# Will this change to a Trainium2 kernel pass its check?

The kernel runs 3 model parts in a row (beit, dsv2, gptneo) on the 8 cores of one Trainium2 chip. It is written with Tile and Bass and kept as a source tree under src/, which a build step joins into one file. The check builds it, runs it in the instruction-level simulator with the race detector on, and compares the outputs with a reference. The source before the change passes.

## The change

~~~diff
--- a/src/beit/attention.py
+++ b/src/beit/attention.py
@@ -18,7 +18,7 @@
         softmax.rows(env, p[:], s[:])
         for r in range(TT):
             nc.tensor.transpose(turned[:, h, r, :], p[:, r * 128 : (r + 1) * 128], env.k["eye"])
-        env.evac.copy(pT[:, h], turned[:, h])
+        nc.scalar.copy(pT[:, h], turned[:, h])
     mix = env.ps.take(SMALL, (128,))
     for h in range(HEADS):
         lanes = slice(h * DH, (h + 1) * DH)
--- a/src/common/consts.py
+++ b/src/common/consts.py
@@ -1,8 +1,8 @@
 from src.common.arena import Buf
 from src.common.types import ALU, AX, BF, F32, P
-COLS = {"eye": P, "flip": P, "turn": P, "mask": P, "ones": P, "fold": 16}
+COLS = {"eye": P, "flip": P, "turn": P, "mask": P, "ones": P, "fold": 16, "twin": P, "twin_turn": P}
 NEVER = -(2.0**100)
-BUFS = [Buf("const.all", (sum(COLS.values()),), BF, "start", "end"), Buf("const.wide", (P + 1,), F32, "start", "neo.attention"), Buf("const.power", (16,), F32, "start", "end")]
+BUFS = [Buf("const.all", (sum(COLS.values()),), BF, "start", "end"), Buf("const.wide", (P + 1,), F32, "start", "neo.attention")]
 class Consts:
     def __init__(self, nc, arena):
         self.all, self.start, at = arena["const.all"], {}, 0
@@ -17,11 +17,12 @@
         nc.gpsimd.memset(self["ones"], 1.0)
         for c in range(0, P, 32):
             nc.gpsimd.tensor_copy(self["turn"][:, c : c + 32], self["eye"][:, c ^ 32 : (c ^ 32) + 32])
+        for n, half in (("twin", 64), ("twin_turn", 64)):
+            for c in (0, half):
+                nc.gpsimd.tensor_copy(self[n][:, c : c + half], self["turn" if n == "twin_turn" else "eye"][:, :half])
         wide = arena["const.wide"]
         nc.gpsimd.tensor_copy(wide[:, :P], self["eye"])
         nc.gpsimd.memset(wide[:, P:], 1.0)
-        self.power = arena["const.power"]
-        nc.gpsimd.memset(self.power[:], -0.5)
         self.eye32, self.ones32 = wide[:, :P], wide[:, P:]
         with nc.allow_low_precision("sums of one 1 and zeros"):
             nc.vector.tensor_reduce(self["fold"], self["eye"].rearrange("p (r t) -> p t r", t=16), axis=AX.X, op=ALU.add)
--- a/src/common/norms.py
+++ b/src/common/norms.py
@@ -2,9 +2,10 @@
 from src.common.matmul import accumulate
 from src.common.types import ACT, ALU, BF, F32
 CHUNK = 512
-def rsqrt(env, v, n):
-    out = env.small.tile([128, n], F32, name="rsqrt")
-    env.nc.gpsimd.tensor_tensor(out[:], v, env.k.power[:, :n], ALU.pow)
+def rsqrt(env, v, shape, scale=1.0, eps=0.0):
+    out = env.small.tile([128, *shape], F32, name="rsqrt")
+    env.nc.scalar.activation(out[:], v, ACT.Ln, bias=eps, scale=scale)
+    env.nc.scalar.activation(out[:], out[:], ACT.Exp, scale=-0.5)
     return out
 def rows_mean_rstd(env, tiles, width, eps):
     nc, n = env.nc, width // CHUNK
@@ -14,9 +15,7 @@
         for c in range(n):
             nc.vector.bn_stats(out=parts[:, c, :], in_=x[:, c * CHUNK : (c + 1) * CHUNK])
         nc.vector.bn_aggr(out=both[:, i, :], in_=parts[:])
-    v = env.small.tile([128, len(tiles)], F32, name="var")
-    nc.vector.tensor_scalar(v[:], both[:, :, 1], eps, None, ALU.add)
-    r = rsqrt(env, v[:], len(tiles))
+    r = rsqrt(env, both[:, :, 1], (len(tiles),), eps=eps)
     return [(both[:, i, 0:1], r[:, i : i + 1]) for i in range(len(tiles))]
 def column_sums(env, x):
     _, blocks, n = x.shape
@@ -27,12 +26,10 @@
     sq = env.small.tile([128, *x.shape[1:]], BF, name="squares")
     env.nc.scalar.activation(sq[:], x, ACT.Square)
     return sq[:]
+def load_tables(env):
+    env.nc.scalar.preload_act_table_set("natural_log_exp_and_others")
 def columns_rms(env, x, count, eps):
-    n = x.shape[2]
-    ps = column_sums(env, squares(env, x))
-    v = env.small.tile([128, n], F32, name="meansq")
-    env.nc.vector.tensor_scalar(v[:], ps[:], 1.0 / count, eps, ALU.mult, ALU.add)
-    return rsqrt(env, v[:], n)
+    return rsqrt(env, column_sums(env, squares(env, x))[:], x.shape[2:], 1.0 / count, eps)
 def columns_layer_norm(env, out, x, bf, count, eps, gain, bias):
     nc, (_, blocks, n) = env.nc, x.shape
     over = lambda t: t[:].unsqueeze(1).to_broadcast([128, blocks, n])
--- a/src/dsv2/config.py
+++ b/src/dsv2/config.py
@@ -2,7 +2,6 @@
 T, D, HALF = 384, 2048, 1024
 HEADS, NOPE, ROPE, DV, LORA = 2, 128, 64, 128, 512
 QW, KVW, LIFTW = HEADS * (NOPE + ROPE), LORA + ROPE, HEADS * (NOPE + DV)
-KVX = LORA + 4 * ROPE
 EXPERT, SHARED = 704, 176
 HID = EXPERT + SHARED
 TT, KH, KT, KL, MT = T // 128, HALF // 128, D // 128, LORA // 128, 7
--- a/src/dsv2/fold.py
+++ b/src/dsv2/fold.py
@@ -1,31 +1,16 @@
 from src.common.banks import TURN
 from src.common.types import ALU, BF
-from src.dsv2.config import HEADS, KH, LORA, NOPE, OWN, ROPE, T, TT
+from src.dsv2.config import HEADS, KH, NOPE, OWN, ROPE, T, TT
 def run(env):
     nc, sb = env.nc, env.sb
-    env.vec.turn("dsv2")
-    add = lambda out, lo, hi: nc.gpsimd.tensor_tensor(out, lo, hi, ALU.add)
-    twice = lambda ap, n: ap.unsqueeze(1).to_broadcast([128, 2, n])
-    raw, out = sb["dsv2.w_kv"], sb["dsv2.wf_kv"]
-    for j in range(KH):
-        lo, hi = scaled(env, raw, j)
-        add(out[:, j, :LORA], lo[:, :LORA], hi[:, :LORA])
-        key, swapped = (out[:, j, c : c + 2 * ROPE].rearrange("p (h c) -> p h c", h=2) for c in (LORA, LORA + 2 * ROPE))
-        add(key, twice(lo[:, LORA:], ROPE), twice(hi[:, LORA:], ROPE))
-        for c in (0, 32):
-            other = slice(LORA + 32 - c, LORA + 64 - c)
-            add(swapped[:, :, c : c + 32], twice(lo[:, other], 32), twice(hi[:, other], 32))
     raw, out = sb["dsv2.w_q"], sb["dsv2.wf_q"]
     for j in range(KH):
-        lo, hi = (half.rearrange("p (h c) -> p h c", h=HEADS) for half in scaled(env, raw, j))
+        nc.scalar.mul(raw[:, 1, j, :], raw[:, 1, j, :], env.vec("dsv2.g_a", KH + j))
+        lo, hi = (raw[:, half, j, :].rearrange("p (h c) -> p h c", h=HEADS) for half in (0, 1))
         for part in (slice(0, NOPE), slice(NOPE, NOPE + ROPE)):
             at, n = HEADS * part.start, HEADS * (part.stop - part.start)
-            add(out[:, j, at : at + n].rearrange("p (h c) -> p h c", h=HEADS), lo[:, :, part], hi[:, :, part])
-def scaled(env, raw, j):
-    for half in (0, 1):
-        w = raw[:, half, j, :]
-        env.nc.vector.tensor_scalar(w, w, env.vec("dsv2.g_a", half * KH + j), None, ALU.mult)
-        yield w
+            to = out[:, j, at : at + n].rearrange("p (h c) -> p h c", h=HEADS)
+            nc.vector.scalar_tensor_tensor(to, lo[:, :, part], env.vec("dsv2.g_a", j), hi[:, :, part], ALU.mult, ALU.add)
 def tables(env):
     nc, sb = env.nc, env.sb
     nc.vector.memset(sb["dsv2.gate_mixed"][64:, :], 1.0)
--- a/src/dsv2/hand.py
+++ b/src/dsv2/hand.py
@@ -1,24 +1,46 @@
 from src.common import norms
 from src.common.banks import SMALL
 from src.common.matmul import accumulate
-from src.common.types import ALU, F32, SHARE
-from src.dsv2.config import EPS, HALF, KH, KL, KVX, LORA
+from src.common.types import ALU, BF, F32, SHARE
+from src.dsv2.config import EPS, HALF, KH, KL, LORA, ROPE
+KEY, NORM = KL, KL + 1
+BLOCKS = KL + 3
 def run(env, a):
-    nc, sb, w = env.nc, env.sb, env.sb["dsv2.wf_kv"]
-    y, h, out = sb["beit.yT"][:, a + 1], sb["dsv2.hT_own"][:, a], sb["dsv2.latT_own"][:, a]
-    over = lambda t, n: t[:].unsqueeze(1).to_broadcast([128, n, SHARE])
-    nc.vector.tensor_tensor(h, y, over(norms.columns_rms(env, y, HALF, EPS), KH), ALU.mult)
-    env.ex.gather(sb["dsv2.hT"][:, a], h, "R p j t -> S p R j t")
-    ps = env.ps.take(SMALL, (KVX // 128, SHARE))
-    for m in range(KVX // 128):
-        accumulate(nc, ps[:, m, :], [(w[:, j, m * 128 : (m + 1) * 128], h[:, j, :]) for j in range(KH)])
-    own = slice(a * SHARE, (a + 1) * SHARE)
+    nc, sb, w = env.nc, env.sb, env.sb["dsv2.w_kv"]
+    y, out = sb["beit.yT"][:, a + 1], sb["dsv2.latT_own"][:, a]
+    over = lambda t, n: t.unsqueeze(1).to_broadcast([128, n, SHARE])
+    env.ex.gather(sb["dsv2.hT"][:, a], y, "R p j t -> S p R j t")
+    h = env.small.tile([128, 2, KH, SHARE], BF, name="gained")
+    for half in (0, 1):
+        gain = env.vec("dsv2.g_a")[:, half * KH : (half + 1) * KH].unsqueeze(2).to_broadcast([128, KH, SHARE])
+        nc.vector.tensor_tensor(h[:, half], y, gain, ALU.mult)
+    ps = env.ps.take(SMALL, (KL + 1, SHARE))
+    product = lambda out, cols: accumulate(nc, out, [(w[:, half, j, cols], h[:, half, j, :]) for half in (0, 1) for j in range(KH)])
+    for m in range(KL):
+        product(ps[:, m, :], slice(m * 128, (m + 1) * 128))
+    product(ps[:ROPE, KEY, :], slice(LORA, LORA + ROPE))
+    v = env.small.tile([128, 2, SHARE], F32, name="both_v")
+    nc.vector.tensor_scalar(v[:, 0], norms.column_sums(env, norms.squares(env, y))[:], 1.0 / HALF, EPS, ALU.mult, ALU.add)
+    key = env.small.tile([128, SHARE], BF, name="key")
+    nc.vector.tensor_copy(key[:ROPE], ps[:ROPE, KEY, :])
+    mean = env.small.tile([128, SHARE], F32, name="mean_lat")
+    nc.vector.tensor_scalar(mean[:], norms.column_sums(env, norms.squares(env, ps[:, :KL]))[:], 1.0 / LORA, None, ALU.mult)
+    nc.vector.scalar_tensor_tensor(v[:, 1], v[:, 0], EPS, mean[:], ALU.mult, ALU.add)
+    r = norms.rsqrt(env, v[:], (2, SHARE))
+    lat = env.small.tile([128, KL, SHARE], F32, name="lat")
+    nc.vector.tensor_tensor(lat[:], ps[:, :KL], over(r[:, 1], KL), ALU.mult)
+    nc.vector.tensor_tensor(out[:, :KL], lat[:], env.vec.spread("dsv2.g_c", SHARE), ALU.mult)
+    turn_key(env, out[:, KEY], key, r[:, 0], a)
+    nc.vector.tensor_copy(out[:, NORM], r[:, 0])
+    nc.vector.tensor_tensor(out[:, NORM + 1], r[:, 0], out[:, NORM], ALU.subtract)
+    env.ex.gather(sb["dsv2.latT"][:, a], out, "R p j t -> S p R j t")
+def turn_key(env, out, key, r, a):
+    nc, own = env.nc, slice(a * SHARE, (a + 1) * SHARE)
+    ps = env.ps.take(SMALL, (2, SHARE))
     turn = env.small.tile([128, 2, SHARE], F32, name="turn")
-    for i, table in enumerate(("cos", "sin")):
-        nc.vector.tensor_tensor(turn[:, i], ps[:, KL + i], sb[f"dsv2.{table}_ownT"][:, own], ALU.mult)
-    nc.vector.tensor_tensor(out[:, KL], turn[:, 0], turn[:, 1], ALU.add)
-    lat = env.small.tile([128, KL, SHARE], F32, name="lat")
-    nc.vector.tensor_tensor(lat[:], ps[:, :KL], over(norms.columns_rms(env, ps[:, :KL], LORA, EPS), KL), ALU.mult)
-    nc.vector.tensor_tensor(out[:, :KL], lat[:], env.vec.spread("dsv2.g_c", SHARE), ALU.mult)
-    env.ex.gather(sb["dsv2.latT"][:, a], out, "R p j t -> S p R j t")
+    for i, (table, angles) in enumerate((("twin", "cos"), ("twin_turn", "sin"))):
+        nc.tensor.matmul(ps[:, i, :], lhsT=env.k[table][:ROPE], rhs=key[:ROPE], start=True, stop=True)
+        nc.vector.tensor_tensor(turn[:, i], ps[:, i], env.sb[f"dsv2.{angles}_ownT"][:, own], ALU.mult)
+    nc.vector.tensor_tensor(turn[:, 0], turn[:, 0], turn[:, 1], ALU.add)
+    nc.vector.tensor_tensor(out, turn[:, 0], r, ALU.mult)
 
--- a/src/dsv2/lift.py
+++ b/src/dsv2/lift.py
@@ -1,12 +1,13 @@
 from src.common.banks import WIDE
 from src.common.matmul import accumulate
 from src.dsv2.config import DV, HEADS, KL
+from src.dsv2.hand import KEY
 def run(env, a):
     nc, sb, flat = env.nc, env.sb, env.sb["dsv2.lat_flat"]
     here, lat = slice(a * 128, (a + 1) * 128), sb["dsv2.latT"][:, a]
     w = sb["dsv2.w_lift"][:].rearrange("p j (h c) -> p j h c", h=HEADS)
     nc.vector.tensor_copy(flat[:].rearrange("p j (r t) -> p r j t", r=8), lat[:, :, :KL, :])
-    nc.scalar.copy(sb["dsv2.k_rotT"][:, here].rearrange("p (r t) -> p r t", r=8), lat[:, :, KL, :])
+    nc.scalar.copy(sb["dsv2.k_rotT"][:, here].rearrange("p (r t) -> p r t", r=8), lat[:, :, KEY, :])
     ps = env.ps.take(WIDE, (HEADS, 128))
     for h in range(HEADS):
         accumulate(nc, ps[:, h, :], [(w[:, j, h, :DV], flat[:, j, :]) for j in range(KL)])
--- a/src/dsv2/plan.py
+++ b/src/dsv2/plan.py
@@ -2,22 +2,22 @@
 from src.common.arena import Buf
 from src.common.stream import Load
 from src.common.types import BF, F32, SHARE
-from src.dsv2.config import D, EXPERT, HEADS, HID, KH, KL, KT, KVW, KVX, LIFTW, MT, OWN, QW, SHARED, T, TT, VECTORS
+from src.dsv2.hand import BLOCKS
+from src.dsv2.config import D, EXPERT, HEADS, HID, KH, KL, KT, KVW, LIFTW, MT, OWN, QW, SHARED, T, TT, VECTORS
 BUFS = [
     *vectors.bufs("dsv2", VECTORS, "dsv2.experts"),
     Buf("dsv2.w_q", (2, KH, QW), BF, "start", "dsv2.fold"),
-    Buf("dsv2.w_kv", (2, KH, KVW), BF, "start", "dsv2.fold"),
+    Buf("dsv2.w_kv", (2, KH, KVW), BF, "start", "beit.ffn"),
     Buf("dsv2.wf_q", (KH, QW), BF, "dsv2.fold", "dsv2.attention"),
-    Buf("dsv2.wf_kv", (KH, KVX), BF, "dsv2.fold", "beit.ffn"),
     *(Buf(f"dsv2.{n}", (TT, 32), BF, "start", "dsv2.fold") for n in ("cos", "sin")),
     *(Buf(f"dsv2.{n}_own", (32,), BF, "start", "dsv2.fold", OWN) for n in ("cos", "sin")),
     Buf("dsv2.wide", (TT, 128), BF, "dsv2.fold", "dsv2.fold"),
     *(Buf(f"dsv2.{n}T", (T,), BF, "dsv2.fold", "dsv2.attention") for n in ("cos", "sin")),
     *(Buf(f"dsv2.{n}_ownT", (OWN,), BF, "dsv2.fold", "beit.ffn") for n in ("cos", "sin")),
-    Buf("dsv2.hT_own", (TT, KH, SHARE), BF, "beit.ffn", "dsv2.attention"),
-    Buf("dsv2.latT_own", (TT, KL + 1, SHARE), BF, "beit.ffn", "dsv2.attention"),
+    Buf("dsv2.latT_own", (TT, BLOCKS, SHARE), BF, "beit.ffn", "dsv2.attention"),
     Buf("dsv2.qT", (HEADS, T), BF, "dsv2.attention", "dsv2.attention"),
     Buf("dsv2.q_raw", (128,), BF, "dsv2.attention", "dsv2.attention"),
+    Buf("dsv2.q_norm", (128,), F32, "dsv2.attention", "dsv2.attention"),
     Buf("dsv2.q_sin", (128,), F32, "dsv2.attention", "dsv2.attention"),
     Buf("dsv2.q_rotT", (T,), BF, "dsv2.attention", "dsv2.attention"),
     Buf("dsv2.w_lift", (KL, LIFTW), BF, "start", "dsv2.attention"),
@@ -42,7 +42,7 @@
     Buf("dsv2.yT", (TT, KT, SHARE), BF, "dsv2.experts", "end"),
     Buf("dsv2.y_rows", (D,), BF, "dsv2.experts", "end", SHARE),
     Buf("dsv2.hT", (TT, 8, KH, SHARE), BF, "beit.qkv", "dsv2.attention"),
-    Buf("dsv2.latT", (TT, 8, KL + 1, SHARE), BF, "beit.qkv", "dsv2.attention"),
+    Buf("dsv2.latT", (TT, 8, BLOCKS, SHARE), BF, "beit.qkv", "dsv2.attention"),
     Buf("dsv2.parts", (TT, D), BF, "dsv2.attention", "end"),
     Buf("dsv2.h2T_all", (TT, 8, KT, SHARE), BF, "dsv2.attention", "dsv2.experts"),
 ]
--- a/src/dsv2/query.py
+++ b/src/dsv2/query.py
@@ -2,18 +2,20 @@
 from src.common.matmul import accumulate
 from src.common.types import ALU
 from src.dsv2.config import HEADS, KH
+from src.dsv2.hand import NORM
 def run(env, a):
     nc, sb, w = env.nc, env.sb, env.sb["dsv2.wf_q"]
-    here, acts, raw = slice(a * 128, (a + 1) * 128), sb["dsv2.hT"][:, a], sb["dsv2.q_raw"]
+    here, acts, raw, norm = slice(a * 128, (a + 1) * 128), sb["dsv2.hT"][:, a], sb["dsv2.q_raw"], sb["dsv2.q_norm"]
     ps = env.ps.take(WIDE, (HEADS + 1, 128))
     for m in (HEADS, 0, 1):
         accumulate(nc, ps[:, m, :], [(w[:, j, m * 128 : (m + 1) * 128], acts[:, :, j, :]) for j in range(KH)])
-        if m == HEADS:
-            nc.scalar.copy(raw[:], ps[:, m, :])
+    parts = sb["dsv2.latT"][:, a]
+    nc.vector.tensor_tensor(norm[:].rearrange("p (r t) -> p r t", r=8), parts[:, :, NORM, :], parts[:, :, NORM + 1, :], ALU.add)
+    nc.vector.tensor_tensor(raw[:], ps[:, HEADS, :], norm[:], ALU.mult)
     turned = env.ps.take(SMALL, (128,))
     nc.tensor.matmul(turned[:], lhsT=env.k["turn"], rhs=raw[:], start=True, stop=True)
-    nc.scalar.copy(sb["dsv2.qT"][:, :, here], ps[:, :HEADS, :])
+    nc.vector.tensor_tensor(sb["dsv2.qT"][:, :, here], ps[:, :HEADS, :], norm[:].unsqueeze(1).to_broadcast([128, HEADS, 128]), ALU.mult)
+    nc.vector.tensor_tensor(raw[:], raw[:], sb["dsv2.cosT"][:, here], ALU.mult)
     nc.vector.tensor_tensor(sb["dsv2.q_sin"][:], turned[:], sb["dsv2.sinT"][:, here], ALU.mult)
-    nc.vector.tensor_tensor(raw[:], raw[:], sb["dsv2.cosT"][:, here], ALU.mult)
     nc.vector.tensor_tensor(sb["dsv2.q_rotT"][:, here], sb["dsv2.q_sin"][:], raw[:], ALU.add)
 
--- a/src/schedule.py
+++ b/src/schedule.py
@@ -5,6 +5,7 @@
 from src.beit import plan as beit_plan
 from src.beit import project as beit_project
 from src.beit import qkv as beit_qkv
+from src.common import norms
 from src.common.types import BF
 from src.dsv2 import attention as dsv2_attention
 from src.dsv2 import experts as dsv2_experts
@@ -29,6 +30,7 @@
 def first_half(env):
     env.phase("start")
     env.load_own([*beit_plan.own_loads(env), *dsv2_plan.own_loads(env)])
+    norms.load_tables(env)
     env.phase("beit.norm")
     beit_norm.run(env)
     beit_norm.own(env)
@@ -41,7 +43,9 @@
         steps = [(A, 1), (A, 2), (P, 1), (A, 3), (P, 2), (A, 0), (P, 3)]
         for stage, t in steps:
             stage(env, t)
+        env.tc.no_sync_barrier()
         env.phase("dsv2.fold")
+        env.vec.turn("dsv2")
         dsv2_fold.tables(env)
         dsv2_fold.run(env)
         env.phase("beit.ffn")
~~~

## Review

The diff changes buffers, adds a preload of activation tables and a barrier, and drops the fold of w_kv. In src/schedule.py, in which order do the phases run, and where do folds, hand, lift and query sit relative to each other?

~~~text
$ cat -n src/schedule.py | sed -n '1,80p'
1	from src.beit import attention as beit_attention
2	from src.beit import ffn as beit_ffn
3	from src.beit import finish as beit_finish
4	from src.beit import norm as beit_norm
5	from src.beit import plan as beit_plan
6	from src.beit import project as beit_project
7	from src.beit import qkv as beit_qkv
8	from src.common.types import BF
9	from src.dsv2 import attention as dsv2_attention
10	from src.dsv2 import experts as dsv2_experts
11	from src.dsv2 import finish as dsv2_finish
12	from src.dsv2 import fold as dsv2_fold
13	from src.dsv2 import hand as dsv2_hand
14	from src.dsv2 import lift as dsv2_lift
15	from src.dsv2 import plan as dsv2_plan
16	from src.dsv2 import project as dsv2_project
17	from src.dsv2 import query as dsv2_query
18	from src.gptneo import attention as neo_attention
19	from src.gptneo import cache as neo_cache
20	from src.gptneo import finish as neo_finish
21	from src.gptneo import norm as neo_norm
22	from src.gptneo import plan as neo_plan
23	from src.gptneo import project as neo_project
24	from src.gptneo import qkv as neo_qkv
25	PHASES = [
26	    "start", "beit.norm", "beit.qkv", "beit.attention", "dsv2.fold", "beit.ffn", "dsv2.attention", "beit.output",
27	    "neo.cache", "dsv2.experts", "neo.attention", "end",
28	]
29	def first_half(env):
30	    env.phase("start")
31	    env.load_own([*beit_plan.own_loads(env), *dsv2_plan.own_loads(env)])
32	    env.phase("beit.norm")
33	    beit_norm.run(env)
34	    beit_norm.own(env)
35	    env.phase("beit.qkv")
36	    with env.ex.open("beit", [env.sb[n] for n in (*beit_plan.LANDING, *dsv2_plan.HANDED)], 18):
37	        beit_qkv.run(env)
38	        env.tc.no_sync_barrier()
39	        env.phase("beit.attention")
40	        A, P, U, D, F = beit_attention.run, beit_project.run, beit_ffn.up, beit_ffn.down, beit_finish.run
41	        steps = [(A, 1), (A, 2), (P, 1), (A, 3), (P, 2), (A, 0), (P, 3)]
42	        for stage, t in steps:
43	            stage(env, t)
44	        env.phase("dsv2.fold")
45	        dsv2_fold.tables(env)
46	        dsv2_fold.run(env)
47	        env.phase("beit.ffn")
48	        H = lambda env, t: dsv2_hand.run(env, t - 1)
49	        steps = [(U, 1), (D, 1), (P, 0), (U, 2), (D, 2), (U, 3), (F, 1), (H, 1), (D, 3), (U, 0), (F, 2), (H, 2), (D, 0), (F, 3), (H, 3), (F, 0)]
50	        for stage, t in steps:
51	            stage(env, t)
52	def second_half(env):
53	    env.phase("dsv2.attention")
54	    env.landing["beit_rows"] = env.nc.dram_tensor("beit_rows", [8, 64, 1024], BF)
55	    env.landing["dsv2_rows"] = env.nc.dram_tensor("dsv2_rows", [3, 8, 16, 2048], BF)
56	    landing = [*(env.sb[n] for n in (*dsv2_plan.LANDING, *neo_plan.LANDING)), *env.landing.values()]
57	    with env.ex.open("dsv2", landing, 16):
58	        Q, L, A, P, N = dsv2_query.run, dsv2_lift.run, dsv2_attention.run, dsv2_project.run, dsv2_project.norm
59	        steps = [(Q, 0), (L, 0), (A, 0), (P, 0), (Q, 1), (L, 1), (A, 1), (P, 1), (N, 0), (Q, 2), (L, 2), (A, 2), (P, 2), (N, 1), (N, 2)]
60	        for stage, a in steps:
61	            stage(env, a)
62	        env.phase("beit.output")
63	        beit_finish.output(env)
64	        env.phase("neo.cache")
65	        neo_cache.run(env)
66	        env.phase("dsv2.experts")
67	        U, D, F = dsv2_experts.up, dsv2_experts.down, dsv2_finish.run
68	        U(env, 0), D(env, 0), U(env, 2), D(env, 2)
69	        F(env, 0)
70	        U(env, 1, range(0, 4))
71	        neo_norm.run(env)
72	        U(env, 1, range(4, 7))
73	        env.phase("neo.attention")
74	        neo_qkv.run(env)
75	        F(env, 2)
76	        neo_attention.run(env)
77	        neo_project.run(env)
78	        D(env, 1)
79	        neo_finish.base(env)
80	        neo_finish.run(env)
~~~

How does src/common/arena.py place a buffer, and which phases does it treat as its lifetime?

~~~text
$ cat -n src/common/arena.py | sed -n '1,45p'
1	from typing import NamedTuple
2	from src.common.types import F32, P
3	ALIGN = 64
4	class Buf(NamedTuple):
5	    name: str
6	    shape: tuple
7	    dtype: object
8	    first: str
9	    last: str
10	    rows: int = P
11	    @property
12	    def bytes(self):
13	        n = 4 if self.dtype == F32 else 2
14	        for s in self.shape:
15	            n *= s
16	        return -(-n // ALIGN) * ALIGN
17	def place(bufs, stages):
18	    at = {name: i for i, name in enumerate(stages)}
19	    spans = {b.name: (at[b.first], at[b.last]) for b in bufs}
20	    assert len(spans) == len(bufs), "two buffers of one name"
21	    offsets, done = {}, []
22	    for b in sorted(bufs, key=lambda b: (-b.bytes, b.name)):
23	        lo, hi = spans[b.name]
24	        assert lo <= hi, b.name
25	        taken = sorted((offsets[o.name], offsets[o.name] + o.bytes) for o in done if spans[o.name][0] <= hi and lo <= spans[o.name][1])
26	        spot = 0
27	        for start, end in taken:
28	            if spot + b.bytes <= start:
29	                break
30	            spot = max(spot, end)
31	        offsets[b.name] = spot
32	        done.append(b)
33	    return offsets, max(offsets[b.name] + b.bytes for b in bufs)
34	class Arena:
35	    def __init__(self, pool, bufs, stages):
36	        self.pool, self.bufs, self.made = pool, {b.name: b for b in bufs}, {}
37	        self.offsets, self.used = place(bufs, stages)
38	        self.at, self.now = {name: i for i, name in enumerate(stages)}, 0
39	    def __getitem__(self, name):
40	        b = self.bufs[name]
41	        assert self.at[b.first] <= self.now <= self.at[b.last], f"{name} used outside {b.first}..{b.last}"
42	        if name not in self.made:
43	            label = name.replace(".", "_")
44	            self.made[name] = self.pool.tile([b.rows, *b.shape], b.dtype, name=label, tag=label, offset=self.offsets[name])
45	        return self.made[name]
~~~

Placement is first fit by size and phase span, and use outside a span is an assertion error. yT is now a gather source and w_kv lives longer. What lifetime does the beit plan give beit.yT, now the source of the gather into dsv2.hT?

~~~text
$ cat -n src/beit/plan.py | sed -n '1,54p'
1	from src.beit.config import D, DH, FF, HEADS, KT, MT, OWN, SPAN, T, TT, VECTORS
2	from src.common import vectors
3	from src.common.arena import Buf
4	from src.common.stream import Load
5	from src.common.types import BF, F32, SHARE
6	BUFS = [
7	    *vectors.bufs("beit", VECTORS, "beit.ffn"),
8	    *(Buf(f"beit.in{t}", (D,), BF, "start", "beit.norm") for t in range(TT)),
9	    *(Buf(f"beit.xn{t}", (D,), BF, "beit.norm", "beit.norm") for t in range(TT)),
10	    Buf("beit.hT", (KT, T), BF, "beit.norm", "beit.qkv"),
11	    *(Buf(f"beit.w_{n}", (KT, 128), BF, "start", "beit.qkv") for n in "qkv"),
12	    Buf("beit.x_own", (D,), BF, "start", "beit.norm", OWN),
13	    Buf("beit.base_a", (KT, OWN), F32, "beit.norm", "beit.ffn"),
14	    Buf("beit.qT", (T,), BF, "beit.qkv", "beit.attention"),
15	    Buf("beit.kT", (T,), BF, "beit.qkv", "beit.attention"),
16	    Buf("beit.v", (TT, HEADS * DH), BF, "beit.qkv", "beit.attention"),
17	    Buf("beit.bias", (HEADS, SPAN), BF, "start", "beit.attention"),
18	    *(Buf(f"beit.p{i}", (T,), BF, "beit.attention", "beit.attention") for i in range(4)),
19	    *(Buf(f"beit.pT{i}", (HEADS, TT, 128), BF, "beit.attention", "beit.attention") for i in range(2)),
20	    Buf("beit.mixT", (TT, 128), BF, "beit.attention", "beit.attention"),
21	    Buf("beit.w_o", (8, D), BF, "start", "beit.ffn"),
22	    Buf("beit.x2T", (TT, KT, SHARE), F32, "beit.attention", "beit.ffn"),
23	    Buf("beit.base_m", (TT, KT, SHARE), F32, "beit.attention", "beit.ffn"),
24	    Buf("beit.h2T", (TT, KT, SHARE), BF, "beit.attention", "beit.ffn"),
25	    Buf("beit.w_up", (KT, FF), BF, "start", "beit.ffn"),
26	    *(Buf(f"beit.hid{i}", (MT, 128), BF, "beit.ffn", "beit.ffn") for i in range(2)),
27	    Buf("beit.w_down", (MT, D), BF, "start", "beit.ffn"),
28	    Buf("beit.part", (TT, D), BF, "beit.ffn", "beit.ffn"),
29	    Buf("beit.yT", (TT, KT, SHARE), BF, "beit.ffn", "beit.output"),
30	    Buf("beit.y_flat", (KT, OWN), BF, "beit.output", "beit.output"),
31	    Buf("beit.y_rows", (D,), BF, "beit.output", "beit.output", OWN),
32	    Buf("beit.mix_all", (TT, 8, SHARE), BF, "beit.qkv", "beit.ffn"),
33	    Buf("beit.h2T_all", (TT, 8, KT, SHARE), BF, "beit.qkv", "beit.ffn"),
34	    Buf("beit.parts", (TT, D), BF, "beit.qkv", "beit.ffn"),
35	]
36	LANDING = ("beit.mix_all", "beit.h2T_all", "beit.parts")
37	def loads(env):
38	    ins = env.ins
39	    whole = lambda tile: tile[:]
40	    blocks = lambda ap: ap.rearrange("(j p) n -> p j n", p=128)
41	    out = [Load(f"beit.in{t}", whole, ins["beit_x"][t * 128 : (t + 1) * 128, :]) for t in range(TT)]
42	    out += vectors.loads("beit", VECTORS, ins)
43	    out += [Load(f"beit.w_{n}", whole, blocks(ins[f"beit_w_{n}"][:, :])) for n in "qkv"]
44	    out.append(Load("beit.bias", whole, windows(ins["beit_pos_bias"])))
45	    out.append(Load("beit.w_o", whole, blocks(ins["beit_w_o"][:, :])))
46	    out.append(Load("beit.w_up", whole, blocks(ins["beit_w_up"][:, :])))
47	    out.append(Load("beit.w_down", whole, blocks(ins["beit_w_down"][:, :])))
48	    return out
49	def own_loads(env):
50	    own = env.ins["beit_x"][:, :].rearrange("(a s t) d -> s a t d", a=TT, s=8)
51	    return [("beit.x_own", TT, own)]
52	def windows(bias):
53	    ap = bias[:, :]
54	    return type(ap)(ap.tensor, ap.offset, [[1, 128], [1023, HEADS], [1, SPAN]])
~~~

The plan gives yT beit.ffn to beit.output. The new hand keeps one SMALL tile over two column_sums. How many slots has SMALL in src/common/banks.py, and how does take rotate them?

~~~text
$ cat -n src/common/banks.py | sed -n '1,14p'
1	from src.common.types import F32, P
2	BANK = 2048
3	WIDE = (0, 1, 2, 3)
4	TURN = (4, 5)
5	SMALL = (6, 7)
6	class Banks:
7	    def __init__(self, pool):
8	        self.pool, self.count, self.turn = pool, 0, {}
9	    def take(self, ring, shape, dtype=F32, rows=P):
10	        i = self.turn.get(ring, 0)
11	        self.turn[ring] = (i + 1) % len(ring)
12	        self.count += 1
13	        label = f"bank{ring[i]}_{self.count}"
14	        return self.pool.tile([rows, *shape], dtype, name=label, tag=label, offset=ring[i] * BANK)
~~~

SMALL holds banks 6 and 7. In src/common/norms.py, which tiles do column_sums, squares and rsqrt take, and from which pools?

~~~text
$ cat -n src/common/norms.py | sed -n '1,46p'
1	from src.common.banks import SMALL
2	from src.common.matmul import accumulate
3	from src.common.types import ACT, ALU, BF, F32
4	CHUNK = 512
5	def rsqrt(env, v, n):
6	    out = env.small.tile([128, n], F32, name="rsqrt")
7	    env.nc.gpsimd.tensor_tensor(out[:], v, env.k.power[:, :n], ALU.pow)
8	    return out
9	def rows_mean_rstd(env, tiles, width, eps):
10	    nc, n = env.nc, width // CHUNK
11	    both = env.small.tile([128, len(tiles), 2], F32, name="both")
12	    for i, x in enumerate(tiles):
13	        parts = env.small.tile([128, n, 6], F32, name="parts")
14	        for c in range(n):
15	            nc.vector.bn_stats(out=parts[:, c, :], in_=x[:, c * CHUNK : (c + 1) * CHUNK])
16	        nc.vector.bn_aggr(out=both[:, i, :], in_=parts[:])
17	    v = env.small.tile([128, len(tiles)], F32, name="var")
18	    nc.vector.tensor_scalar(v[:], both[:, :, 1], eps, None, ALU.add)
19	    r = rsqrt(env, v[:], len(tiles))
20	    return [(both[:, i, 0:1], r[:, i : i + 1]) for i in range(len(tiles))]
21	def column_sums(env, x):
22	    _, blocks, n = x.shape
23	    ps = env.ps.take(SMALL, (n,))
24	    accumulate(env.nc, ps[:], [(env.k["ones"], x[:, j, :]) for j in range(blocks)])
25	    return ps
26	def squares(env, x):
27	    sq = env.small.tile([128, *x.shape[1:]], BF, name="squares")
28	    env.nc.scalar.activation(sq[:], x, ACT.Square)
29	    return sq[:]
30	def columns_rms(env, x, count, eps):
31	    n = x.shape[2]
32	    ps = column_sums(env, squares(env, x))
33	    v = env.small.tile([128, n], F32, name="meansq")
34	    env.nc.vector.tensor_scalar(v[:], ps[:], 1.0 / count, eps, ALU.mult, ALU.add)
35	    return rsqrt(env, v[:], n)
36	def columns_layer_norm(env, out, x, bf, count, eps, gain, bias):
37	    nc, (_, blocks, n) = env.nc, x.shape
38	    over = lambda t: t[:].unsqueeze(1).to_broadcast([128, blocks, n])
39	    mean = env.small.tile([128, n], F32, name="mean")
40	    nc.vector.tensor_scalar(mean[:], column_sums(env, bf)[:], 1.0 / count, None, ALU.mult)
41	    c = env.small.tile([128, blocks, n], F32, name="centered")
42	    nc.vector.tensor_tensor(c[:], x, over(mean), ALU.subtract)
43	    rstd = columns_rms(env, c[:], count, eps)
44	    nc.vector.tensor_tensor(c[:], c[:], over(rstd), ALU.mult)
45	    nc.vector.tensor_tensor(c[:], c[:], gain, ALU.mult)
46	    nc.vector.tensor_tensor(out, c[:], bias, ALU.add)
~~~

In src/dsv2/hand.py, which order of PSUM takes and reads did the old stage have?

~~~text
$ cat -n src/dsv2/hand.py | sed -n '1,23p'
1	from src.common import norms
2	from src.common.banks import SMALL
3	from src.common.matmul import accumulate
4	from src.common.types import ALU, F32, SHARE
5	from src.dsv2.config import EPS, HALF, KH, KL, KVX, LORA
6	def run(env, a):
7	    nc, sb, w = env.nc, env.sb, env.sb["dsv2.wf_kv"]
8	    y, h, out = sb["beit.yT"][:, a + 1], sb["dsv2.hT_own"][:, a], sb["dsv2.latT_own"][:, a]
9	    over = lambda t, n: t[:].unsqueeze(1).to_broadcast([128, n, SHARE])
10	    nc.vector.tensor_tensor(h, y, over(norms.columns_rms(env, y, HALF, EPS), KH), ALU.mult)
11	    env.ex.gather(sb["dsv2.hT"][:, a], h, "R p j t -> S p R j t")
12	    ps = env.ps.take(SMALL, (KVX // 128, SHARE))
13	    for m in range(KVX // 128):
14	        accumulate(nc, ps[:, m, :], [(w[:, j, m * 128 : (m + 1) * 128], h[:, j, :]) for j in range(KH)])
15	    own = slice(a * SHARE, (a + 1) * SHARE)
16	    turn = env.small.tile([128, 2, SHARE], F32, name="turn")
17	    for i, table in enumerate(("cos", "sin")):
18	        nc.vector.tensor_tensor(turn[:, i], ps[:, KL + i], sb[f"dsv2.{table}_ownT"][:, own], ALU.mult)
19	    nc.vector.tensor_tensor(out[:, KL], turn[:, 0], turn[:, 1], ALU.add)
20	    lat = env.small.tile([128, KL, SHARE], F32, name="lat")
21	    nc.vector.tensor_tensor(lat[:], ps[:, :KL], over(norms.columns_rms(env, ps[:, :KL], LORA, EPS), KL), ALU.mult)
22	    nc.vector.tensor_tensor(out[:, :KL], lat[:], env.vec.spread("dsv2.g_c", SHARE), ALU.mult)
23	    env.ex.gather(sb["dsv2.latT"][:, a], out, "R p j t -> S p R j t")
~~~

The third take of hand, the latent sums, returns to the bank of ps, which lat reads later. Hazards: that reuse; w_kv, latT and arena overlap; gather of yT; w_q in-place scaling; activation tables; the barrier. What do the docs say about a pool tile placed over a tile that still has readers, release and deadlock?

~~~text
$ grep -rnE 'overlap|deadlock|release|no_sync_barrier|preload_act|offset=' docs
(library or docs, not printed)
~~~

The docs grep pointed to docs/trainium-docs/programming-models/02-tile.md, line 48, on tiles placed by hand. For the third SMALL take over ps: what does Tile do when the older tile is read after the newer one is written?

~~~text
$ cat -n docs/trainium-docs/programming-models/02-tile.md | sed -n '20,80p'
(library or docs, not printed)
~~~

In src/common/matmul.py, how does accumulate issue its matmuls, so that the write of the latent sums is the first write of its tile?

~~~text
$ cat -n src/common/matmul.py | sed -n '1,4p'
1	def accumulate(nc, out, pairs):
2	    pairs = list(pairs)
3	    for i, (lhsT, rhs) in enumerate(pairs):
4	        nc.tensor.matmul(out, lhsT=lhsT, rhs=rhs, start=i == 0, stop=i == len(pairs) - 1)
~~~

accumulate's first matmul is the first write. Open: exact memory packing, numerics of the new rsqrt, waits after the barrier. The question now: does the scheduler stop on the cycle around the bank of ps in hand?

## Verdict

1. The change applies the norm after the kv product in dsv2/hand.py, so the PSUM tile ps is taken before two column_sums; the old stage made one before the take and one after.
2. banks.py line 5: SMALL is banks 6 and 7; take (lines 9 to 14) alternates them with a new tag, offset ring[i] * BANK. Old takes: bank A sums, bank B ps, bank A sums; ps stayed alone.
3. Changed takes: A for ps, B for sums of y, then A again for the latent sums, both at the start of that bank.
4. 02-tile.md line 48: a first write at an offset waits for the last use of tiles written earlier on its bytes. The last use of ps is the vector tensor_tensor into lat. That needs r, hence v[:, 1], mean and the latent sums. Those matmuls (matmul.py line 4) wait for lat: a cycle that fires at the first hand.
5. yT as gather source: beit/plan.py line 29 keeps it to beit.output, past the end of the exchange in schedule.py; that closes early reuse.
6. Longer w_kv: arena.py keeps overlapping spans apart; the capacity is not proved. Activation tables, w_q scaling and numerics stay open, but the build likely stops first.
7. Greatest risk: step 4, deadlock.

Forecast: deadlock.

## The check

~~~text
tile_stack_beit_dsv2_gptneo.py: 41 modules, 1095 lines
E   concourse.bass_interp.DeadlockException: Deadlock detected!
E   Tile dsv2_w_down_1711 (needed by I-3646, InstRemoteWaitInc from src/common/stream.py:24) is waiting for a slot of tag 'dsv2_w_down' (without tag= or offset=, a tile's tag is its name) of pool 'arena' (bufs=1); live tiles on the bytes of that tag's free slots: beit_base_m_595, dsv2_w_kv_144.
E   Tile neo_w_o_2272 (needed by I-3655, InstRemoteWaitInc from src/common/stream.py:24) is waiting for a slot of tag 'neo_w_o' (without tag= or offset=, a tile's tag is its name) of pool 'arena' (bufs=1); live tiles on the bytes of that tag's free slots: dsv2_w_o_147.
E   Tile neo_w_q_2268 (needed by I-3651, InstRemoteWaitInc from src/common/stream.py:24) is waiting for a slot of tag 'neo_w_q' (without tag= or offset=, a tile's tag is its name) of pool 'arena' (bufs=1); live tiles on the bytes of that tag's free slots: dsv2_hT_330, dsv2_wf_q_933.
E   Tile neo_w_v_2270 (needed by I-3653, InstRemoteWaitInc from src/common/stream.py:24) is waiting for a slot of tag 'neo_w_v' (without tag= or offset=, a tile's tag is its name) of pool 'arena' (bufs=1); live tiles on the bytes of that tag's free slots: dsv2_latT_331, dsv2_wf_q_933.
E   Tile bank7_57_1327 (needed by I-1328, InstMatmult from src/common/matmul.py:4) is waiting for a slot of tag 'bank7_57' (without tag= or offset=, a tile's tag is its name) of pool 'banks' (bufs=1); live tiles on the bytes of that tag's free slots: bank7_55_1228.
E   Tile neo_v_past_2271 (needed by I-3654, InstRemoteWaitInc from src/common/stream.py:24) is waiting for a slot of tag 'neo_v_past' (without tag= or offset=, a tile's tag is its name) of pool 'arena' (bufs=1); live tiles on the bytes of that tag's free slots: neo_k_past_1712.
E   If tiles on the same bytes must be live at the same time, give one of them other bytes, for example with offset= or a larger ring window.
Core 0 deadlocked waiting for tile slot dsv2_w_down_1711 (space=SB, bytes=3670016, tag=Some("dsv2_w_down_arena_95")) in I-3646
Core 0 deadlocked waiting for tile slot neo_w_o_2272 (space=SB, bytes=1048576, tag=Some("neo_w_o_arena_95")) in I-3655
Core 0 deadlocked waiting for tile slot neo_w_q_2268 (space=SB, bytes=1048576, tag=Some("neo_w_q_arena_95")) in I-3651
Core 0 deadlocked waiting for tile slot neo_w_v_2270 (space=SB, bytes=1048576, tag=Some("neo_w_v_arena_95")) in I-3653
Core 0 deadlocked waiting for tile slot bank7_57_1327 (space=PSUM, bytes=262144, tag=Some("bank7_57_banks_101")) in I-1328
Core 0 deadlocked waiting for tile slot neo_v_past_2271 (space=SB, bytes=1048576, tag=Some("neo_v_past_arena_95")) in I-3654
(cores stuck: [0]; every core's waits and its program are in check.log)
1 failed
~~~

## Finding the cause

The build stops in a scheduler deadlock: bank7_57, needed by a matmul of accumulate, waits for bank7_55, which is still live. Which waits of bank7_55 and of the tiles near it does check.log show?

~~~text
$ grep -rnE 'bank7_5[57]|bank6_5[4-8]|lat_[0-9]|mean_lat|both_v' check.log
17345:Core 0 deadlocked waiting for tile slot bank7_57_1327 (space=PSUM, bytes=262144, tag=Some("bank7_57_banks_101")) in instruction I-1328
17539:E   Tile bank7_57_1327 (needed by I-1328, InstMatmult from src/common/matmul.py:4) is waiting for a slot of tag 'bank7_57' (without tag= or offset=, a tile's tag is its name) of pool 'banks' (bufs=1); live tiles on the bytes of that tag's free slots: bank7_55_1228.
~~~

In the changed src/dsv2/hand.py, at which lines do the first three SMALL takes and the reads of ps stand?

~~~text
$ cat -n src/dsv2/hand.py | sed -n '1,46p'
1	from src.common import norms
2	from src.common.banks import SMALL
3	from src.common.matmul import accumulate
4	from src.common.types import ALU, BF, F32, SHARE
5	from src.dsv2.config import EPS, HALF, KH, KL, LORA, ROPE
6	KEY, NORM = KL, KL + 1
7	BLOCKS = KL + 3
8	def run(env, a):
9	    nc, sb, w = env.nc, env.sb, env.sb["dsv2.w_kv"]
10	    y, out = sb["beit.yT"][:, a + 1], sb["dsv2.latT_own"][:, a]
11	    over = lambda t, n: t.unsqueeze(1).to_broadcast([128, n, SHARE])
12	    env.ex.gather(sb["dsv2.hT"][:, a], y, "R p j t -> S p R j t")
13	    h = env.small.tile([128, 2, KH, SHARE], BF, name="gained")
14	    for half in (0, 1):
15	        gain = env.vec("dsv2.g_a")[:, half * KH : (half + 1) * KH].unsqueeze(2).to_broadcast([128, KH, SHARE])
16	        nc.vector.tensor_tensor(h[:, half], y, gain, ALU.mult)
17	    ps = env.ps.take(SMALL, (KL + 1, SHARE))
18	    product = lambda out, cols: accumulate(nc, out, [(w[:, half, j, cols], h[:, half, j, :]) for half in (0, 1) for j in range(KH)])
19	    for m in range(KL):
20	        product(ps[:, m, :], slice(m * 128, (m + 1) * 128))
21	    product(ps[:ROPE, KEY, :], slice(LORA, LORA + ROPE))
22	    v = env.small.tile([128, 2, SHARE], F32, name="both_v")
23	    nc.vector.tensor_scalar(v[:, 0], norms.column_sums(env, norms.squares(env, y))[:], 1.0 / HALF, EPS, ALU.mult, ALU.add)
24	    key = env.small.tile([128, SHARE], BF, name="key")
25	    nc.vector.tensor_copy(key[:ROPE], ps[:ROPE, KEY, :])
26	    mean = env.small.tile([128, SHARE], F32, name="mean_lat")
27	    nc.vector.tensor_scalar(mean[:], norms.column_sums(env, norms.squares(env, ps[:, :KL]))[:], 1.0 / LORA, None, ALU.mult)
28	    nc.vector.scalar_tensor_tensor(v[:, 1], v[:, 0], EPS, mean[:], ALU.mult, ALU.add)
29	    r = norms.rsqrt(env, v[:], (2, SHARE))
30	    lat = env.small.tile([128, KL, SHARE], F32, name="lat")
31	    nc.vector.tensor_tensor(lat[:], ps[:, :KL], over(r[:, 1], KL), ALU.mult)
32	    nc.vector.tensor_tensor(out[:, :KL], lat[:], env.vec.spread("dsv2.g_c", SHARE), ALU.mult)
33	    turn_key(env, out[:, KEY], key, r[:, 0], a)
34	    nc.vector.tensor_copy(out[:, NORM], r[:, 0])
35	    nc.vector.tensor_tensor(out[:, NORM + 1], r[:, 0], out[:, NORM], ALU.subtract)
36	    env.ex.gather(sb["dsv2.latT"][:, a], out, "R p j t -> S p R j t")
37	def turn_key(env, out, key, r, a):
38	    nc, own = env.nc, slice(a * SHARE, (a + 1) * SHARE)
39	    ps = env.ps.take(SMALL, (2, SHARE))
40	    turn = env.small.tile([128, 2, SHARE], F32, name="turn")
41	    for i, (table, angles) in enumerate((("twin", "cos"), ("twin_turn", "sin"))):
42	        nc.tensor.matmul(ps[:, i, :], lhsT=env.k[table][:ROPE], rhs=key[:ROPE], start=True, stop=True)
43	        nc.vector.tensor_tensor(turn[:, i], ps[:, i], env.sb[f"dsv2.{angles}_ownT"][:, own], ALU.mult)
44	    nc.vector.tensor_tensor(turn[:, 0], turn[:, 0], turn[:, 1], ALU.add)
45	    nc.vector.tensor_tensor(out, turn[:, 0], r, ALU.mult)
~~~

In src/dsv2/project.py, does the caller of norms.columns_rms hold a SMALL tile over two further takes, as hand does?

~~~text
$ cat -n src/dsv2/project.py | sed -n '1,27p'
1	from src.common import norms, reduce
2	from src.common.banks import WIDE
3	from src.common.matmul import accumulate
4	from src.common.types import ALU, BF, F32, SHARE
5	from src.dsv2.config import D, EPS, HEADS, KH, KT, TT
6	def run(env, a):
7	    nc, sb, part = env.nc, env.sb, env.sb[f"dsv2.part{a % 2}"]
8	    for c in range(0, D, 512):
9	        ps = env.ps.take(WIDE, (512,))
10	        accumulate(nc, ps[:], [(sb["dsv2.mixT"][:, a, h, :], sb["dsv2.w_o"][:, h, c : c + 512]) for h in range(HEADS)])
11	        env.evac.copy(part[:, c : c + 512], ps[:])
12	    env.ex.swap(sb["dsv2.parts"][:, a], part[:], "R (S t) n -> S (R t) n")
13	def norm(env, a):
14	    nc, sb = env.nc, env.sb
15	    x2, h = sb["dsv2.x2T"][:, a], env.small.tile([128, KT, SHARE], F32, name="centered")
16	    ps = reduce.columns(env, sb["dsv2.parts"][:, a], KT)
17	    halves = lambda ap: ap.rearrange("p (h j) t -> p h j t", h=2)
18	    y = sb["beit.yT"][:, a + 1].unsqueeze(1).to_broadcast([128, 2, KH, SHARE])
19	    nc.vector.tensor_tensor(halves(x2), halves(ps[:]), y, ALU.add)
20	    r = norms.columns_rms(env, x2, D, EPS)
21	    nc.vector.tensor_tensor(h[:], x2, r[:].unsqueeze(1).to_broadcast([128, KT, SHARE]), ALU.mult)
22	    nc.vector.tensor_tensor(sb["dsv2.h2T"][:, a], h[:], env.vec.spread("dsv2.g_m", SHARE), ALU.mult)
23	    env.ex.gather(sb["dsv2.h2T_all"][:, a], sb["dsv2.h2T"][:, a], "R p j t -> S p R j t")
24	    if a == TT - 1:
25	        rounded = env.small.tile([128, KT, SHARE], BF, name="rounded2")
26	        nc.scalar.copy(rounded[:], x2)
27	        env.ex.gather(sb["neo.res"][:], rounded[:], "R p j t -> S p R j t")
~~~

hand.py showed the takes at lines 17, 23 and 27, with ps read last at line 31; check.log showed I-1328, a PE matmult, waiting for the slot of bank7_57. norm in project.py reads ps last at line 19, before the take made through columns_rms at line 20, so it holds ps over no later take. Does the kernel pass once the sums of y are taken before ps?

The message names bank7_57, needed by a matmul of src/common/matmul.py line 4, while bank7_55 is live. In changed src/dsv2/hand.py, line 17 takes ps, line 23 takes the sums of y in the other SMALL bank, and line 27 takes the latent sums in the bank of ps, as banks.py lines 5 and 9 to 14 alternate two banks. The first matmul of the latent sums waits for the last use of ps, line 31, which needs r from line 29, hence mean from line 27: a cycle. The change set it off by moving the sums of y, line 23, behind the take of ps. The stream loads in the message likely wait only as a consequence: dsv2_w_down waits for dsv2_w_kv and beit_base_m, which stalled stages still use.

~~~diff
--- a/src/dsv2/hand.py
+++ b/src/dsv2/hand.py
@@ -14,13 +14,13 @@
     for half in (0, 1):
         gain = env.vec("dsv2.g_a")[:, half * KH : (half + 1) * KH].unsqueeze(2).to_broadcast([128, KH, SHARE])
         nc.vector.tensor_tensor(h[:, half], y, gain, ALU.mult)
+    v = env.small.tile([128, 2, SHARE], F32, name="both_v")
+    nc.vector.tensor_scalar(v[:, 0], norms.column_sums(env, norms.squares(env, y))[:], 1.0 / HALF, EPS, ALU.mult, ALU.add)
     ps = env.ps.take(SMALL, (KL + 1, SHARE))
     product = lambda out, cols: accumulate(nc, out, [(w[:, half, j, cols], h[:, half, j, :]) for half in (0, 1) for j in range(KH)])
     for m in range(KL):
         product(ps[:, m, :], slice(m * 128, (m + 1) * 128))
     product(ps[:ROPE, KEY, :], slice(LORA, LORA + ROPE))
-    v = env.small.tile([128, 2, SHARE], F32, name="both_v")
-    nc.vector.tensor_scalar(v[:, 0], norms.column_sums(env, norms.squares(env, y))[:], 1.0 / HALF, EPS, ALU.mult, ALU.add)
     key = env.small.tile([128, SHARE], BF, name="key")
     nc.vector.tensor_copy(key[:ROPE], ps[:ROPE, KEY, :])
     mean = env.small.tile([128, SHARE], F32, name="mean_lat")
~~~

With the sums of y ahead of ps, the latent sums fall into the bank whose last use is already past, and turn_key takes the bank of ps after its last read. The build likely orders everything and the check likely passes; a separate fault in numerics remains possible.

~~~text
tile_stack_beit_dsv2_gptneo.py: 41 modules, 1095 lines
Relative error of output 0 in the simulator: 3.418e-03
Relative error of output 1 in the simulator: 5.861e-03
Relative error of output 2 in the simulator: 6.503e-03
1 passed
~~~

The fix was run again with one part left out at a time (lines of the changed kernel):
- src/dsv2/hand.py:17: needed; without it: E   NameError: name 'v' is not defined
- src/dsv2/hand.py:22: needed; without it: E   concourse.bass_interp.DeadlockException: Deadlock detected!

## Why

In the changed src/dsv2/hand.py, ps, the sums of y and the latent sums are taken from SMALL in that order. take in src/common/banks.py alternates banks 6 and 7, so the latent sums returned to the bank of ps. Their first matmul waited for the last use of ps, the multiplication into lat, which needs r, then mean, then those sums: a cycle. Tile's scheduler stopped at the build, bank7_57 waiting for live bank7_55. With the sums of y moved ahead of the take of ps, the check passed; with the old lines 22 and 23 also left in, it deadlocked again.

In hand, the build deadlocked with two SMALL takes between the take of ps and its last read, the second feeding that read; with one between them, as before the change and in the version that passed, it held.

Read before the verdict: src/schedule.py:1-80, src/common/arena.py:1-45, src/beit/plan.py:1-54, src/common/banks.py:1-14, src/common/norms.py:1-46, src/dsv2/hand.py:1-23, docs/trainium-docs/programming-models/02-tile.md:20-80, src/common/matmul.py:1-4.
